# Will this change to a Trainium2 kernel pass its check?

The kernel runs 4 model parts in a row (lintf, samvit, mingru, tinystar) on the 8 cores of one Trainium2 chip. It is written with Tile and Bass and kept as a source tree under src/, which a build step joins into one file. The check builds it, runs it in the instruction-level simulator with the race detector on, and compares the outputs with a reference. The source before the change passes.

## The change

~~~diff
--- a/src/common/exchange.py
+++ b/src/common/exchange.py
@@ -10,12 +10,19 @@
 def _track(p, arrived, n, dst, sent, m, src):
     p.foreign += [(arrived, n, dst), (sent, m, src)]
     return Sent(Mark(sent, m), Mark(arrived, n))
+def flat(marks):
+    if isinstance(marks, (list, tuple)):
+        return [m for part in marks for m in flat(part)]
+    return [] if marks is None else [marks]
 def _broadcast(p, name, dst, src, ready, **how):
     arrived, sent = _semaphores(p, name)
-    pool = p.pool.after(ready).engine
+    pool, last = p.nc.gpsimd, flat(ready)
+    p.pool.after(last[:-1])
     if not p.entered:
         how["bir_kernel_barrier"], p.entered = GROUP, True
     trigger = pool.remote_dma_broadcast_einops(dst, src, remote_sem=arrived, local_sem=sent, **how)
+    if last:
+        trigger.wait_op(last[-1].sem, last[-1].count, "sem-ge")
     return _track(p, arrived, trigger.ins.remote_sem_inc(), dst, sent, pool.remote_dma_broadcast_local_sem_inc, src)
 def gather(p, name, every, mine, ready):
     return _broadcast(p, name, every, mine, ready, repeat="R p f -> S p R f")
--- a/src/common/norm.py
+++ b/src/common/norm.py
@@ -9,6 +9,13 @@
 def centred(p, out, x, mean, root, mark):
     rows = x.shape[0]
     return p.dve.after(mark).tensor_scalar(out, x, mean[:rows, 0:1], root[:rows, :], ALU.subtract, ALU.mult)
+def centred_halves(p, out, pair, mean, root, shift, mark):
+    rows = out.shape[0]
+    low = p.dve.after(mark).tensor_scalar(out[:, 0:512], pair[:, 0, :], mean[:rows, 0:1], root[:rows, :], ALU.subtract, ALU.mult)
+    m = p.pool.after(mark).tensor_tensor(shift[:rows, :], mean[:rows, 0:1], root[:rows, :], ALU.mult)
+    m = p.pool.after(m).tensor_scalar(shift[:rows, :], shift[:rows, :], -1.0, None, ALU.mult)
+    high = p.act.after(m).activation(out[:, 512:768], pair[:, 1, 0:256], FN.Identity, bias=shift[:rows, :], scale=root[:rows, :])
+    return [low, high]
 def mean_square(p, x, junk, total, root, eps, ready):
     rows, n = x.shape[0], x.shape[1]
     m = p.act.after(ready).activation(junk, x, FN.Square, accum_out=total[:rows, :])
--- a/src/common/stream.py
+++ b/src/common/stream.py
@@ -14,13 +14,15 @@
     def add(self, batches):
         self.order += batches
     def through(self, name, after=None):
-        if after is not None:
-            self.nc.sync.wait_ge(after.sem, after.count)
+        self.hold(after)
         while True:
             batch = self.order.pop(0)
             self.issue(batch)
             if batch.name == name:
                 return
+    def hold(self, mark):
+        if mark is not None:
+            self.nc.sync.wait_ge(mark.sem, mark.count)
     def issue(self, batch):
         slot = self.issued % RING
         self.issued += 1
--- a/src/lintf/attend.py
+++ b/src/lintf/attend.py
@@ -26,6 +26,7 @@
     t, rows = p.t, p.t("l.rows")
     ones = p.pool.memset(t("l.v")[:, :, 64:65], 1.0)
     biases = [p.ident_ready, p.stream.mark("l.rows")]
+    spin(p, 6, 3)
     kb, vb = p.bank[2], p.bank[3]
     k = chain(p, kb.ap, rows_by(t("l.hT"), t("l.wk"), ALL) + [bias_row(p, rows, C.ROW_K, ALL, 128)], [hT, biases, p.stream.mark("l.wk")])
     v = chain(p, vb.ap, rows_by(t("l.hT"), t("l.wv"), ALL) + [bias_row(p, rows, C.ROW_V, ALL, 128)], [p.stream.mark("l.wv")])
@@ -40,9 +41,10 @@
         lo = (h % 2) * 64
         lane = p.pe.after(kv)
         m = (lane if h == 7 else lane.quiet).matmul(out[lo : lo + 64, h // 2, :], t("l.k")[:, h * 64 : h * 64 + 64], t("l.v")[:, h, :], start=True, stop=True)
-    return p.dve.after(m).tensor_copy(t("l.mine"), out)
+    bank.free = p.dve.after(m).tensor_copy(t("l.mine"), out)
+    return bank.free
 def stage(p):
-    spin(p, 6, 5, p.ident_ready)
+    spin(p, 6, 10, p.ident_ready)
     hT = norm(p)
     kv = keys_values(p, hT)
     return kv[0], share(p, kv)
--- a/src/lintf/mix.py
+++ b/src/lintf/mix.py
@@ -3,6 +3,7 @@
 from src.common.mm import bias_col, bias_row, chain, cols_by, rows_by
 from src.common.turn import bf16, turn
 from src.common.vectors import FOUR
+from src.common.warm import spin
 from src.lintf import config as C
 ALL = slice(0, 512)
 RESIDUAL = 7
@@ -44,6 +45,7 @@
 def stage(p, k, states):
     q = queries(p, k)
     residual(p)
+    spin(p, 4, 7)
     state = summed(p, states)
     mT = ratio(p, q, state)
     return chain(p, p.bank[RESIDUAL].ap, rows_by(p.t("l.mT"), p.t("l.wo"), ALL), [mT, p.stream.mark("l.wo")], part="next")
--- a/src/samvit/attend.py
+++ b/src/samvit/attend.py
@@ -7,6 +7,7 @@
 from src.common.warm import spin
 from src.samvit import config as C
 EVEN, ODD = 5, 6
+Q_BANKS, K_BANKS = (2, 3, 7), (0, 1, 2)
 def prepare(p):
     t = p.t
     p.act.engine.preload_act_table(FN.Exp)
@@ -34,20 +35,18 @@
     return marks
 def project(p, hT):
     t, cols = p.t, p.t("s.cols")
-    qb, kb, vb = p.bank[2], p.bank[3], p.bank[4]
+    vb = p.bank[4]
     for j in range(3):
         s = slice(j * 128, j * 128 + 128)
-        q = chain(p, qb.ap[:, s], cols_by(t("s.hT"), t("s.wq"), s), hT)
-    for j in range(3):
-        s = slice(j * 128, j * 128 + 128)
-        k = chain(p, kb.ap[:, s], cols_by(t("s.hT"), t("s.wk"), s))
+        qb, kb = p.bank[Q_BANKS[j]], p.bank[K_BANKS[j]]
+        q = chain(p, qb.ap[:, 0:128], cols_by(t("s.hT"), t("s.wq"), s), [hT, qb.free])
+        q = p.dve.after(q).tensor_scalar(t("s.qT")[:, j, :], qb.ap[:, 0:128], cols[:, C.BIAS_Q + j : C.BIAS_Q + j + 1], C.SCALE, ALU.add, ALU.mult)
+        k = chain(p, kb.ap[:, 0:128], cols_by(t("s.hT"), t("s.wk"), s), kb.free)
+        k = p.act.after(k).activation(t("s.kT")[:, j, :], kb.ap[:, 0:128], FN.Identity, bias=cols[:, C.BIAS_K + j : C.BIAS_K + j + 1])
+        qb.free, kb.free = q, k
     v = chain(p, vb.ap[:, 0:384], rows_by(t("s.hT"), t("s.wv"), slice(0, 384)) + [bias_row(p, t("s.rows"), C.ROW_V, slice(0, 384), 128)])
-    for j in range(3):
-        s = slice(j * 128, j * 128 + 128)
-        q = p.dve.after(q).tensor_scalar(t("s.qT")[:, j, :], qb.ap[:, s], cols[:, C.BIAS_Q + j : C.BIAS_Q + j + 1], C.SCALE, ALU.add, ALU.mult)
-        k = p.act.after(k).activation(t("s.kT")[:, j, :], kb.ap[:, s], FN.Identity, bias=cols[:, C.BIAS_K + j : C.BIAS_K + j + 1])
     v = p.dve.after(v).tensor_copy(t("s.v"), vb.ap[:, 0:384].rearrange("p (h f) -> p h f", h=6))
-    qb.free, kb.free, vb.free = q, k, v
+    vb.free = v
     return [q, k], v
 def stage(p, side):
     return project(p, norm(p, side))
--- a/src/samvit/loads.py
+++ b/src/samvit/loads.py
@@ -9,7 +9,7 @@
     halves = i("w_o").rearrange("(a k p) n -> a p k n", a=2, p=128)
     pick = lambda a: halves[bass.ds(a, 1), :, :, :].rearrange("a p k n -> (a p) k n")
     up, down = tiled(i("w_up")), i("w_down").rearrange("(k p) n -> p k n", p=128)
-    return [
+    first = [
         Batch("s.vec", wide_loads([i(n) for n in C.WIDE], t("s.wide")) + tall_loads([i(n) for n in C.TALL], t("s.tall"))),
         Batch("s.rows", wide_loads([i(n) for n in C.ROWS], t("s.rows"))),
         Batch("s.hank", [(t("s.hank"), bass.AP(i("pos_bias").tensor, 384, [[1, 128], [1023, 6], [1, 128]]))]),
@@ -19,6 +19,8 @@
         Batch("s.own", [(t("s.own"), pick(half))]),
         Batch("s.far", [(t("s.far"), pick(1 - half))]),
         *[Batch(f"s.up{c}", [(t("s.up")[:, 2 * c : 2 * c + 2, :], up[:, 2 * c : 2 * c + 2, :])]) for c in range(3)],
+    ]
+    return first, [
         *[Batch(f"s.down{c}", [(t("s.down")[:, 6 * c : 6 * c + 6, :], down[:, 6 * c : 6 * c + 6, :])]) for c in range(2)],
     ]
 
--- a/src/samvit/mlp.py
+++ b/src/samvit/mlp.py
@@ -1,7 +1,7 @@
 from src.common.gelu import up_gelu
 from src.common.isa import ALU, FN
 from src.common.mm import bias_row, chain
-from src.common.norm import centred, statistics
+from src.common.norm import centred_halves, statistics
 from src.common.turn import bf16, scaled, turn
 from src.common.vectors import SIX
 from src.common.warm import spin
@@ -26,7 +26,7 @@
     t, cols = p.t, p.t("s.cols")
     row = p.pairs[RESIDUAL][:, :, :].rearrange("p a f -> p (a f)")[:, 0:768]
     root = statistics(p, row, C.COLS, t("stat"), t("mean"), t("root")[:, 0:1], C.EPS, x1)
-    xn = centred(p, t("s.xn"), row, t("mean"), t("root")[:, 0:1], root)
+    xn = centred_halves(p, t("s.xn"), p.pairs[RESIDUAL][:, :, :], t("mean"), t("root")[:, 0:1], t("root")[:, 1:2], root)
     turned = turn(p, t("s.xn"), (0, 6), (SIX[0:3], SIX[3:6]), xn)
     marks = []
     for lane, bank, m0, first in ((p.dve, 0, turned[0], 0), (p.act, 6, turned[1], 3)):
--- a/src/schedule.py
+++ b/src/schedule.py
@@ -25,55 +25,55 @@
 from src.tinystar import total as t_total
 PLAN = [*consts.PLAN, *slots.PLAN, *l_plan.PLAN, *s_plan.PLAN, *m_plan.PLAN, *t_plan.PLAN]
 def fill(p, core):
+    first, second = s_loads.batches(p, core)
     m_own, m_late = m_loads.batches(p)
     vec, kn, vn, t_first, t_late = t_loads.batches(p, core)
-    for batches in (l_loads.batches(p), s_loads.batches(p, core), m_own, [vec, kn], m_late, t_first, [vn], t_late):
+    for batches in (first, [kn], second, m_own, m_late, [vec], t_first, [vn], t_late):
         p.stream.add(batches)
 def run(tc, ins, outs):
     with ExitStack() as stack, tc.manual_schedule():
         p = Program(tc, ins, outs, PLAN, stack)
         t, nc = p.t, p.nc
-        fill(p, nc.sync.partition_id())
+        p.stream.add(l_loads.batches(p))
         side = nc.vector.snap(nc.vector.partition_id() // 4)
         p.gathered = slots.gathered(p)
         with p.section("lintf"):
             p.stream.through("l.up0")
+            fill(p, nc.sync.partition_id())
             consts.make(p)
             k, mine = l_attend.stage(p)
             states = exchange.gather(p, "states", t("l.states"), t("l.mine").rearrange("p j f -> p (j f)"), mine)
             p.stream.through("s.own", after=states.here)
             y = l_mlp.stage(p, l_mix.stage(p, k, states))
             rows = exchange.swap(p, "rows", t("l.pair")[:, 0, :], t("l.pair")[:, 1, :], y)
-            p.stream.through("s.down0", after=rows.here)
+            p.stream.through("t.kn", after=rows.here)
+        with p.section("samvit_early"):
+            s_attend.prepare(p)
         with p.section("samvit"):
-            s_attend.prepare(p)
             qk, v = s_attend.stage(p, side)
-            exchange.gather(p, "y0", p.gathered["y0"], t("l.pair")[:, 1, :], v)
             m_windows.prepare(p)
             mT = s_scores.stage(p, qk, v)
             heads = exchange.swap(p, "heads", t("s.other"), t("s.mT").rearrange("p j r -> p (j r)"), mT)
-            p.stream.through("m.gate", after=heads.here)
+            p.stream.through("m.wo", after=heads.here)
             s_mlp.early(p, mT)
             part = s_mlp.stage(p, heads)
             halves = exchange.scatter(p, "halves", t("s.halves"), t("s.part"), part, "R (m S j) c -> S (R m j) c", m=4, j=4)
-            p.stream.through("m.up", after=halves.here)
+            p.stream.through("m.gate", after=halves.here)
         with p.section("mingru"):
             m_scan.prepare(p)
+            t_keys.turn(p, range(0, 12), (4, 5, 6, 7), t_keys.double(p))
             piece, y1 = m_windows.stage(p, None)
             pieces = exchange.gather(p, "pieces", t("m.pieces"), t("m.piece").rearrange("p k r -> p (k r)"), piece)
-            p.stream.through("t.wv", after=pieces.here)
-            t_keys.turn(p, range(0, 8), (0, 1), t_keys.double(p))
-            warm.spin(p, 1, 7)
+            p.stream.through("m.up", after=pieces.here)
+            warm.spin(p, 1, 9)
             g = m_scan.stage(p, pieces)
             trail = exchange.scatter(p, "trail", t("m.gT"), t("m.g"), g)
+            exchange.gather(p, "y0", p.gathered["y0"], t("l.pair")[:, 1, :], None)
             exchange.gather(p, "y1", p.gathered["y1"], t("m.y1"), y1)
             p.stream.through("t.down", after=trail.here)
             m_mlp.early(p)
-            t_keys.turn(p, range(8, 12), (0, 1))
-            warm.spin(p, 1, 4)
+            warm.spin(p, 1, 6)
             m_mlp.stage(p, trail)
-        outputs.by_rank(p, p.outs[0], p.gathered["y0"])
-        outputs.by_fours(p, p.outs[1], p.gathered["y1"], 0, 16, 0)
         with p.section("tinystar"):
             t_query.prepare(p)
             q, kv = t_query.stage(p)
@@ -81,6 +81,10 @@
             h2 = t_mlp.project(p, mT)
             h2s = exchange.gather(p, "h2s", t("t.h2s"), t("t.h2T").rearrange("p k r -> p (k r)"), h2)
             exchange.gather(p, "y2", p.gathered["y2"], t("m.y2"), h2)
+            p.stream.hold(h2s.here)
+        outputs.by_rank(p, p.outs[0], p.gathered["y0"])
+        outputs.by_fours(p, p.outs[1], p.gathered["y1"], 0, 16, 0)
+        with p.section("tinystar_mlp"):
             shares = exchange.scatter(p, "shares", t("t.shares"), t("t.part"), t_mlp.stage(p, h2s), "R p (S c) -> S p R c")
             exchange.gather(p, "all", t("t.all"), t("t.y"), t_total.stage(p, shares))
         outputs.by_fours(p, p.outs[2], p.gathered["y2"], 7, 3, 0)
--- a/src/tinystar/mlp.py
+++ b/src/tinystar/mlp.py
@@ -1,7 +1,7 @@
 from src.common.gelu import up_gelu
 from src.common.isa import ALU, FN
 from src.common.mm import bias_row, chain, rows_by
-from src.common.norm import centred, statistics
+from src.common.norm import centred_halves, statistics
 from src.common.vectors import SIX
 from src.tinystar import config as C
 from src.tinystar.residual import B, PAIR, banks
@@ -12,7 +12,7 @@
         x1 = chain(p, out, rows_by(t("t.mT"), t("t.wo"), C.COLS[c]), [mT, p.stream.mark("t.wo")], part="next")
     row = p.pairs[PAIR][:B, :, :].rearrange("p a f -> p (a f)")[:, 0:768]
     root = statistics(p, row, C.COLS, t("stat"), t("mean"), t("root")[:, 0:1], C.EPS, x1)
-    xn = centred(p, t("t.xn"), row, t("mean"), t("root")[:, 0:1], root)
+    xn = centred_halves(p, t("t.xn"), p.pairs[PAIR][:B, :, :], t("mean"), t("root")[:, 0:1], t("root")[:, 1:2], root)
     m, src = turned(p, t("t.xn"), SIX, 1, xn)
     p.dve.tensor_scalar(t("t.eighth"), t("t.rows")[0:2, :], 0.125, None, ALU.mult)
     h2 = affine(p, t("t.h2T"), src, C.TILES_M, C.GAIN_M, C.BIAS_M, m)
~~~

## Review

The change touches exchanges, DMA batch order, PSUM banks and warm-up spins. Which files make up src/?

~~~text
$ wc -l src/*
    1 src/NAME
  206 src/build.py
   51 src/common/arena.py
   18 src/common/consts.py
    9 src/common/elu.py
   32 src/common/exchange.py
   17 src/common/gelu.py
    8 src/common/isa.py
   38 src/common/lanes.py
   16 src/common/mm.py
   16 src/common/norm.py
    7 src/common/outputs.py
   50 src/common/program.py
   16 src/common/slots.py
   46 src/common/stream.py
   20 src/common/turn.py
   34 src/common/vectors.py
    8 src/common/warm.py
   48 src/lintf/attend.py
    9 src/lintf/config.py
   19 src/lintf/loads.py
   49 src/lintf/mix.py
   33 src/lintf/mlp.py
   36 src/lintf/plan.py
   16 src/main.py
    7 src/mingru/config.py
   15 src/mingru/loads.py
   37 src/mingru/mlp.py
   47 src/mingru/plan.py
   27 src/mingru/scan.py
   29 src/mingru/windows.py
   53 src/samvit/attend.py
   13 src/samvit/config.py
   23 src/samvit/loads.py
   53 src/samvit/mlp.py
   43 src/samvit/plan.py
   48 src/samvit/scores.py
   88 src/schedule.py
   73 src/tinystar/attend.py
   12 src/tinystar/config.py
   15 src/tinystar/keys.py
   42 src/tinystar/loads.py
   31 src/tinystar/mlp.py
   55 src/tinystar/plan.py
   61 src/tinystar/query.py
   11 src/tinystar/residual.py
    5 src/tinystar/total.py
 1591 total
~~~

The listing shows 47 files and 1591 lines, with the shared helpers in src/common. What does src/common/exchange.py do with readiness marks and the pool queue before the change?

~~~text
$ cat -n src/common/exchange.py | sed -n '1,32p'
1	from concourse.replica_groups import get_cc_xor_peer_info
2	from src.common.isa import GROUP
3	from src.common.lanes import Mark
4	CORES_PER_NODE = 128
5	class Sent:
6	    def __init__(self, here, there):
7	        self.here, self.there = here, there
8	def _semaphores(p, name):
9	    return [p.tc.alloc_semaphore(f"{name}_{end}", fresh=True) for end in ("in", "out")]
10	def _track(p, arrived, n, dst, sent, m, src):
11	    p.foreign += [(arrived, n, dst), (sent, m, src)]
12	    return Sent(Mark(sent, m), Mark(arrived, n))
13	def _broadcast(p, name, dst, src, ready, **how):
14	    arrived, sent = _semaphores(p, name)
15	    pool = p.pool.after(ready).engine
16	    if not p.entered:
17	        how["bir_kernel_barrier"], p.entered = GROUP, True
18	    trigger = pool.remote_dma_broadcast_einops(dst, src, remote_sem=arrived, local_sem=sent, **how)
19	    return _track(p, arrived, trigger.ins.remote_sem_inc(), dst, sent, pool.remote_dma_broadcast_local_sem_inc, src)
20	def gather(p, name, every, mine, ready):
21	    return _broadcast(p, name, every, mine, ready, repeat="R p f -> S p R f")
22	def scatter(p, name, out, mine, ready, pattern="R p S f -> S p R f", **sizes):
23	    return _broadcast(p, name, out, mine, ready, rearrange=pattern, sizes=sizes or None)
24	def swap(p, name, theirs, mine, ready):
25	    arrived, sent = _semaphores(p, name)
26	    pool = p.nc.gpsimd
27	    for arm in pool.switch_core_id(n=CORES_PER_NODE):
28	        peer = get_cc_xor_peer_info(arm.logical, 4)
29	        pool.wait_ge(ready.sem, ready.count)
30	        pool.remote_dma(theirs, mine, remote_sem=arrived, local_sem=sent, pid=peer.peer_pid, routing_id=peer.peer_routing_id, dma_engine_mask=peer.peer_dma_mask)
31	    n = bin(peer.peer_dma_mask).count("1")
32	    return _track(p, arrived, n, theirs, sent, n, mine)
~~~

The listing shows a 38-line src/common/lanes.py beside the exchange helper. How do after, engine and quiet place waits and increments?

~~~text
$ cat -n src/common/lanes.py | sed -n '1,38p'
1	EPOCH = [0]
2	class Mark:
3	    def __init__(self, sem, count):
4	        self.sem, self.count, self.epoch = sem, count, EPOCH[0]
5	class Quiet:
6	    def __init__(self, lane):
7	        self.lane = lane
8	    def __getattr__(self, op):
9	        return lambda *args, **how: self.lane.issue(op, False, args, how)
10	class Lane:
11	    def __init__(self, name, engine, sem):
12	        self.name, self.engine, self.sem = name, engine, sem
13	        self.quiet = Quiet(self)
14	        self.begin()
15	    def begin(self):
16	        self.count, self.covered, self.seen, self.touched = 0, True, {}, {}
17	    def after(self, *marks):
18	        for m in marks:
19	            if isinstance(m, (list, tuple)):
20	                self.after(*m)
21	            elif m is not None and m.epoch == EPOCH[0] and self.seen.get(id(m.sem), 0) < m.count:
22	                self.engine.wait_ge(m.sem, m.count)
23	                self.seen[id(m.sem)] = m.count
24	        return self
25	    def issue(self, op, marked, args, how):
26	        for a in (*args, *how.values()):
27	            tensor = getattr(a, "tensor", None)
28	            if tensor is not None and tensor.name not in self.touched:
29	                self.touched[tensor.name] = a
30	        inst = getattr(self.engine, op)(*args, **how)
31	        self.covered = marked
32	        if not marked:
33	            return None
34	        inst.then_inc(self.sem, 1)
35	        self.count += 1
36	        return Mark(self.sem, self.count)
37	    def __getattr__(self, op):
38	        return lambda *args, **how: self.issue(op, True, args, how)
~~~

The listing shows a 50-line src/common/program.py. How are sections, banks, pairs and foreign semaphores handled there?

~~~text
$ cat -n src/common/program.py | sed -n '1,50p'
1	from contextlib import contextmanager
2	from src.common.arena import Arena
3	from src.common.lanes import EPOCH, Lane
4	from src.common.stream import Stream
5	class Bank:
6	    def __init__(self, ap):
7	        self.ap, self.free = ap, None
8	class Program:
9	    def __init__(self, tc, ins, outs, plan, stack):
10	        self.tc, self.nc = tc, tc.nc
11	        nc = tc.nc
12	        self.ins = {k: v[tuple(slice(None) for _ in v.shape)] for k, v in ins.items()}
13	        self.outs = [v[:, :] for v in outs]
14	        engines = dict(pe=nc.tensor, act=nc.scalar, dve=nc.vector, pool=nc.gpsimd)
15	        self.lanes = {k: Lane(k, e, tc.alloc_semaphore("lane_" + k)) for k, e in engines.items()}
16	        self.pe, self.act, self.dve, self.pool = (self.lanes[k] for k in engines)
17	        self.arena = Arena(tc, plan, stack)
18	        self.pairs = self.arena.pairs
19	        self.bank = [Bank(self.pairs[i // 2][:, i % 2, :]) for i in range(8)]
20	        self.stream = Stream(self)
21	        self.entered = False
22	    def t(self, name):
23	        return self.arena.ap(name)
24	    @contextmanager
25	    def section(self, name):
26	        done = {}
27	        EPOCH[0] += 1
28	        with self.tc.tile_critical(name=name, done=done):
29	            for lane in self.lanes.values():
30	                lane.begin()
31	            for bank in self.bank:
32	                bank.free = None
33	            self.stream.begin()
34	            self.finished, self.foreign = {}, []
35	            yield
36	            self.stream.finish(done)
37	            for sem, count, ap in self.foreign:
38	                done.setdefault((sem, count), []).append(whole(ap))
39	            for lane in self.lanes.values():
40	                assert lane.covered, f"{name}: the last instructions of {lane.name} raise nothing"
41	                if lane.count:
42	                    late = [whole(a) for n, a in lane.touched.items() if n not in self.finished]
43	                    done.setdefault((lane.sem, lane.count), []).extend(late)
44	            for tensor, mark in self.finished.values():
45	                done.setdefault((mark.sem, mark.count), []).append(tensor)
46	    def finish(self, ap, mark):
47	        self.finished[ap.tensor.name] = (whole(ap), mark)
48	def whole(ap):
49	    t = ap.tensor
50	    return t[tuple(slice(None) for _ in t.shape)]
~~~

Exchange marks are Mark objects; the lane skips marks of an older epoch or counts already seen, and the section resets lanes and bank.free. The y0 gather now reads l.pair much later. Does src/common/slots.py place it, and who shares its bytes until when?

~~~text
$ cat -n src/common/slots.py | sed -n '1,16p'
1	from src.common.arena import pack
2	from src.common.isa import BF16
3	PLAN = pack("recv", 0, ("l_attend", "t_sum"), [
4	    ("l.states", (128, 8, 260), BF16),
5	    ("l.pair", (128, 2, 512), BF16),
6	    ("s.other", (128, 384), BF16),
7	    ("s.halves", (128, 768), BF16),
8	    ("m.pieces", (128, 8, 192), BF16),
9	    ("m.gT", (128, 8, 40), BF16),
10	    ("t.h2s", (128, 8, 72), BF16),
11	    ("t.shares", (96, 8, 96), BF16),
12	    ("t.all", (96, 8, 96), BF16),
13	])
14	OUTPUTS = {"y0": (128, 8, 512), "y1": (64, 8, 768), "y2": (40, 8, 512)}
15	def gathered(p):
16	    return {n: p.nc.dram_tensor("gathered_" + n, list(s), BF16)[:, :, :] for n, s in OUTPUTS.items()}
~~~

The projections of samvit are rewritten onto other banks. The scores stage follows the projections and shares the PSUM banks. Which banks does src/samvit/scores.py use, and which waits does it place?

~~~text
$ cat -n src/samvit/scores.py | sed -n '1,48p'
1	from src.common.isa import ALU, FN, X
2	from src.common.turn import bf16
3	from src.samvit.attend import EVEN, ODD
4	MIX = 7
5	def scores(p, par, qk):
6	    t, lo, bank = p.t, par * 64, p.bank[(EVEN, ODD)[par]]
7	    for j in range(3):
8	        lane = p.pe.after(qk)
9	        m = (lane if j == 2 else lane.quiet).matmul(bank.ap[:, j * 128 : j * 128 + 128], t("s.qT")[lo : lo + 64, j, :], t("s.kT")[lo : lo + 64, j, :], start=False, stop=True, skip_group_check=True)
10	    return m
11	def softmax(p, par, m):
12	    t, bank = p.t, p.bank[(EVEN, ODD)[par]]
13	    s = bank.ap[:, 0:384].rearrange("p (j r) -> p j r", j=3)
14	    top, total, pr = t("s.top")[:, par, :], t("s.sum")[:, par, :], t("s.pr")[:, par, :, :]
15	    m = p.dve.after(m).tensor_reduce(top, s, X, ALU.max, negate=True)
16	    for j in range(3):
17	        m = p.act.after(m).activation(pr[:, j, :], s[:, j, :], FN.Exp, bias=top[:, j : j + 1], accum_out=total[:, j : j + 1])
18	    bank.free = m
19	    return m
20	def normalise(p, par, m):
21	    t = p.t
22	    total, pr = t("s.sum")[:, par, :], t("s.pr")[:, par, :, :]
23	    m = p.dve.after(m).reciprocal(total, total)
24	    marks = [p.dve.after(m).tensor_scalar(pr[:, j, :], pr[:, j, :], total[:, j : j + 1], None, ALU.mult) for j in range(3)]
25	    return marks
26	def mixed(p, par, marks, v):
27	    t, lo, bank = p.t, par * 64, p.bank[par]
28	    dst = bf16(bank)[:, 0:384].rearrange("p (j r) -> p j r", j=3)
29	    for j in range(3):
30	        lane = p.pe.after(marks[j], bank.free)
31	        m = (lane if j == 2 else lane.quiet).transpose(dst[:, j, :], t("s.pr")[:, par, j, :], t("ident"))
32	    if par == 0:
33	        m = p.dve.after(m).tensor_copy(t("s.prT")[:, par, :, :], dst)
34	    else:
35	        m = p.act.after(m).copy(t("s.prT")[:, par, :, :], dst)
36	    bank.free = m
37	    return m
38	def stage(p, qk, v):
39	    t, out = p.t, p.bank[MIX].ap[:, 0:384].rearrange("p (j r) -> p j r", j=3)
40	    raw = [scores(p, par, qk) for par in range(2)]
41	    raised = [softmax(p, par, raw[par]) for par in range(2)]
42	    turned = [mixed(p, par, normalise(p, par, raised[par]), v) for par in range(2)]
43	    for par in range(2):
44	        for j in range(3):
45	            lane = p.pe.after(turned[par], v, p.bank[MIX].free)
46	            last = par == 1 and j == 2
47	            m = (lane if last else lane.quiet).matmul(out[par * 64 : par * 64 + 64, j, :], t("s.v")[:, 2 * j + par, :], t("s.prT")[:, par, j, :], start=True, stop=True)
48	    return p.dve.after(m).tensor_copy(t("s.mT"), out)
~~~

Hazards of the change: banks of lintf spins, banks 0, 1, 2, 7 in project, banks 4 to 7 of the key turn, root[:, 1:2], late y0, wait_op. Which banks does src/mingru/windows.py use?

~~~text
$ cat -n src/mingru/windows.py | sed -n '1,29p'
1	from src.common.isa import ALU, FN
2	from src.common.mm import chain
3	from src.common.turn import bf16, turn
4	from src.common.vectors import FOUR
5	from src.mingru import config as C
6	N = C.OWN
7	def prepare(p):
8	    t, ident = p.t, p.t("ident")
9	    p.pool.tensor_tensor(t("m.fold"), ident[:, 0:64], ident[:, 64:128], ALU.add)
10	    p.pool.tensor_copy(t("m.order")[:, 0 : C.CRIT], ident[:N, C.REST : C.ROWS])
11	    p.pool.tensor_copy(t("m.order")[:, C.CRIT : C.ROWS], ident[:N, 0 : C.REST])
12	def stage(p, halves):
13	    t, fold, src = p.t, p.t("m.fold"), p.t("s.halves")
14	    low, twin, high = p.bank[0], p.bank[1], p.bank[2]
15	    a = chain(p, low.ap[:N, :], [(fold, src[:, 0:512])], halves)
16	    b = chain(p, twin.ap[:N, :], [(fold, src[:, 0:512])])
17	    c = chain(p, high.ap[:N, 0:256], [(fold, src[:, 512:768])])
18	    y = p.dve.after(a).tensor_copy(t("m.y1")[:, 0:512], low.ap[:N, :])
19	    total, root = t("m.total")[:, 0:1], t("m.total")[:, 1:2]
20	    s = p.act.after(b).activation(t("m.junk"), twin.ap[:N, :], FN.Square, accum_out=total)
21	    s = p.dve.after(s).tensor_scalar(root, total, 1.0 / C.WIDTH, C.EPS, ALU.mult, ALU.add)
22	    s = p.pool.after(s).tensor_tensor(root, root, t("half")[:N, :], ALU.pow)
23	    xn = p.dve.after(y, s).scalar_tensor_tensor(t("m.xn"), t("m.y1")[:, 0:512], root, t("m.ga"), ALU.mult, ALU.mult)
24	    c = p.act.after(c).copy(t("m.y1")[:, 512:768], high.ap[:N, 0:256])
25	    (m,) = turn(p, t("m.xn"), (3,), (FOUR,), xn)
26	    turned = bf16(p.bank[3])[:, 0 : 4 * N].rearrange("p (k r) -> p k r", k=4)
27	    piece = p.dve.after(m).tensor_copy(t("m.piece"), turned[:, :, 0 : C.SENT])
28	    low.free, twin.free, high.free, p.bank[3].free = y, s, c, piece
29	    return piece, c
~~~

The key turn of all 12 sequences now stands ahead of the windows, on banks 4 to 7; before, sequences 0 to 7 were turned between windows and scan, and 8 to 11 after the scan. Which banks does src/mingru/scan.py use, and does it respect their free marks?

~~~text
$ cat -n src/mingru/scan.py | sed -n '1,27p'
1	from src.common.isa import ALU, FN
2	from src.common.mm import chain
3	from src.common.vectors import columns
4	from src.mingru import config as C
5	def prepare(p):
6	    t = p.t
7	    p.act.engine.preload_act_table(FN.Silu)
8	    m = columns(p, t("m.cols")[:, 0:2], [(t("m.vec"), [slice(0, 128)])], 7, None, p.act)
9	    p.pool.after(m).tensor_scalar(t("m.cols")[:, 2:3], t("m.cols")[:, 1:2], C.SHIFT, 0.5, ALU.add, ALU.mult)
10	def stage(p, pieces):
11	    t, cols = p.t, p.t("m.cols")
12	    f, u, y = (p.bank[b].ap[:, 0 : C.LENGTH] for b in (4, 5, 6))
13	    x = t("m.pieces").rearrange("p r (k m j) -> p k m r j", k=4, j=4)
14	    over = lambda w: [(w[:, k, :], x[:, k, 0:10, :, :]) for k in range(4)]
15	    mf, mu, my = chain(p, f, over(t("m.wf")), [pieces.there, p.stream.mark("m.wf", "m.wu", "m.wy"), [p.bank[b].free for b in (4, 5, 6)]]), chain(p, u, over(t("m.wu"))), chain(p, y, over(t("m.wy")))
16	    th, keep, feed, trail, side = (t("m." + n) for n in ("th", "keep", "feed", "trail", "side"))
17	    a = p.act.after(mf).activation(th, f, FN.Tanh, bias=cols[:, 2:3], scale=0.5)
18	    k = p.dve.after(a).tensor_scalar(keep, th, 0.5, 0.5, ALU.mult, ALU.add)
19	    b = p.pool.after(a).tensor_scalar(feed, th, -0.5, 0.5, ALU.mult, ALU.add)
20	    d = p.dve.after(mu, b).scalar_tensor_tensor(feed, u, cols[:, 0:1], feed, ALU.add, ALU.mult)
21	    s = p.act.after(my).activation(side, y, FN.Silu)
22	    d = p.dve.after(k, d).tensor_tensor_scan(trail, keep, feed, 0.0, ALU.mult, ALU.add)
23	    split = lambda x, first, n: x[:, first : first + 8 * n].rearrange("p (m s j) -> p s m j", s=8, j=4)
24	    for c, (dst, first, n) in enumerate(((slice(0, C.CRIT), 8 * C.REST, C.CRIT), (slice(C.CRIT, C.ROWS), 0, C.REST))):
25	        out = t("m.g")[:, :, dst].rearrange("p s (m j) -> p s m j", j=4)
26	        m = p.dve.after(d, s).tensor_tensor(out, split(trail, first, n), split(side, first, n), ALU.mult)
27	    return m
~~~

The scan waits on free of banks 4, 5, 6. In src/tinystar/keys.py, what do double and turn read and write, and which lanes do they use?

~~~text
$ cat -n src/tinystar/keys.py | sed -n '1,15p'
1	from src.common.turn import bf16
2	def turn(p, seqs, banks, ready=None):
3	    t = p.t
4	    for n, b in enumerate(seqs):
5	        bank = p.bank[banks[n % len(banks)]]
6	        dst = bf16(bank)[:, 0:384]
7	        for i in range(3):
8	            lane = p.pe.after(ready, bank.free)
9	            src = t("t.kn")[:, b, 2 * i : 2 * i + 2, :].rearrange("p j e -> p (j e)")
10	            m = (lane if i == 2 else lane.quiet).transpose(dst[:, i * 128 : i * 128 + 128], src, t("ident"))
11	        out = t("t.kT")[:, b, :, :].rearrange("p i n -> p (i n)")
12	        bank.free = p.dve.after(m).tensor_copy(out, dst) if n % 2 else p.act.after(m).copy(out, dst)
13	def double(p):
14	    t = p.t
15	    return p.dve.tensor_copy(t("t.kn")[64:128, :, 5, :], t("t.kn")[0:64, :, 5, :])
~~~

windows uses banks 0 to 3; the scan waits on free of banks 4, 5, 6 and columns takes bank 7. The key turn leaves bank 7 with a free mark the scan does not wait on. Which banks and waits does src/mingru/mlp.py use?

~~~text
$ cat -n src/mingru/mlp.py | sed -n '1,37p'
1	from src.common.isa import ALU, FN
2	from src.common.mm import bias_row, chain, rows_by
3	from src.common.norm import mean_square
4	from src.common.turn import bf16, turn
5	from src.common.vectors import FOUR
6	from src.common.warm import spin
7	from src.mingru import config as C
8	ALL = slice(0, 512)
9	RESIDUAL = 7
10	RING = ((1, 2), (3, 4), (5, 6))
11	def residual(p):
12	    return p.bank[RESIDUAL].ap[: C.ROWS, :]
13	def early(p):
14	    t = p.t
15	    chain(p, residual(p), [(t("m.order"), t("m.y1")[:, 0:512]), bias_row(p, t("m.rows"), 0, ALL, C.ROWS)], p.bank[RESIDUAL].free, part="first")
16	def stage(p, trail):
17	    t, rows = p.t, C.ROWS
18	    x1 = chain(p, residual(p), rows_by(t("m.gT"), t("m.wo"), ALL), [trail.there, p.stream.mark("m.wo")], part="next")
19	    spin(p, 1, 6)
20	    root = t("root")[:, 0:1]
21	    m = mean_square(p, residual(p), t("m.xn2"), t("root")[:, 1:2], root, C.EPS, x1)
22	    xn = p.dve.after(m).scalar_tensor_tensor(t("m.xn2"), residual(p), root[:rows, :], t("m.gm"), ALU.mult, ALU.mult)
23	    (m,) = turn(p, t("m.xn2"), (0,), (FOUR,), xn)
24	    h2 = p.dve.after(m).tensor_copy(t("m.h2T"), bf16(p.bank[0])[:, 0 : 4 * rows].rearrange("p (k r) -> p k r", k=4))
25	    hid = []
26	    for c, (gb, ub) in enumerate(RING):
27	        for b, w in ((gb, t("m.gate")), (ub, t("m.up"))):
28	            for n in range(4):
29	                j = 4 * c + n
30	                m = chain(p, p.bank[b].ap[:, n * rows : n * rows + rows], [(w[:, k, j * 128 : j * 128 + 128], t("m.h2T")[:, k, :]) for k in range(4)], [h2, p.stream.mark("m.gate", "m.up"), p.bank[b].free])
31	            if b == gb:
32	                view = lambda bank: bank.ap[:, 0 : 4 * rows].rearrange("p (n r) -> p n r", n=4)
33	                g = p.act.after(m).activation(t("m.sg")[:, 4 * c : 4 * c + 4, :], view(p.bank[gb]), FN.Silu)
34	        hid.append(p.dve.after(m, g).tensor_tensor(t("m.hid")[:, 4 * c : 4 * c + 4, :], view(p.bank[ub]), t("m.sg")[:, 4 * c : 4 * c + 4, :], ALU.mult))
35	    steps = [(t("m.hid")[:, j, :], t("m.down")[:, j, :], hid[j // 4], p.stream.mark("m.down")) for j in range(12)]
36	    m = chain(p, residual(p), steps, xn, part="next")
37	    return p.dve.after(m).tensor_copy(t("m.y2"), residual(p))
~~~

columns is called with bank 7 and norm uses root. Over src/common, which lines touch a bank, free or root?

~~~text
$ grep -rnE 'bank|free|root|def columns|def gelu|def up_|def by_|dma_start|return m|after\(' src/common
src/common/mm.py:4:        lane = p.pe.after(ready, marks)
src/common/mm.py:6:    return m
src/common/turn.py:2:def bf16(bank, rows=128):
src/common/turn.py:3:    return bank.ap.bitcast(BF16)[:rows, :]
src/common/turn.py:4:def turn(p, src, banks, tiles, ready):
src/common/turn.py:7:    for b, ks in zip(banks, tiles):
src/common/turn.py:8:        dst = bf16(p.bank[b])
src/common/turn.py:11:            lane = p.pe.after(ready, p.bank[b].free)
src/common/turn.py:14:    return marks
src/common/turn.py:18:            return lane.after(mark).tensor_scalar(out, src, gain, None, ALU.mult)
src/common/turn.py:19:        return lane.after(mark).tensor_scalar(out, src, gain, bias, ALU.mult, ALU.add)
src/common/turn.py:20:    return lane.after(mark).activation(out, src, FN.Identity, bias=0.0 if bias is None else bias, scale=gain)
src/common/norm.py:2:def statistics(p, x, chunks, stat, mean, root, eps, ready):
src/common/norm.py:5:        m = dve.after(ready).bn_stats(stat[:rows, i, :], x[:, c])
src/common/norm.py:6:    m = dve.after(m).bn_aggr(mean[:rows, :], stat[:rows, : len(chunks), :])
src/common/norm.py:7:    m = dve.after(m).tensor_scalar(root[:rows, :], mean[:rows, 1:2], eps, None, ALU.add)
src/common/norm.py:8:    return p.pool.after(m).tensor_tensor(root[:rows, :], root[:rows, :], p.t("half")[:rows, :], ALU.pow)
src/common/norm.py:9:def centred(p, out, x, mean, root, mark):
src/common/norm.py:11:    return p.dve.after(mark).tensor_scalar(out, x, mean[:rows, 0:1], root[:rows, :], ALU.subtract, ALU.mult)
src/common/norm.py:12:def mean_square(p, x, junk, total, root, eps, ready):
src/common/norm.py:14:    m = p.act.after(ready).activation(junk, x, FN.Square, accum_out=total[:rows, :])
src/common/norm.py:15:    m = p.dve.after(m).tensor_scalar(root[:rows, :], total[:rows, :], 1.0 / n, eps, ALU.mult, ALU.add)
src/common/norm.py:16:    return p.pool.after(m).tensor_tensor(root[:rows, :], root[:rows, :], p.t("half")[:rows, :], ALU.pow)
src/common/warm.py:1:def spin(p, bank, count, after=None):
src/common/warm.py:4:    out = p.bank[bank].ap.rearrange("p (a n) -> p a n", a=4)
src/common/warm.py:6:        lane = p.pe.after(after, p.bank[bank].free)
src/common/warm.py:8:    return m
src/common/outputs.py:1:def by_rank(p, out, gathered):
src/common/outputs.py:2:    p.nc.sync.dma_start(out=out.rearrange("(r p) f -> p r f", p=128), in_=gathered)
src/common/outputs.py:3:def by_fours(p, out, gathered, first, count, at):
src/common/outputs.py:7:        p.nc.sync.dma_start(out=rows[first : first + count, j, :, :], in_=mine[at : at + count, j, :, :])
src/common/arena.py:21:        free = WIDTH[dtype]
src/common/arena.py:23:            free *= n
src/common/arena.py:24:        out.append((name, START[region] + at, free, shape, dtype, (STAGES.index(span[0]), STAGES.index(span[1]))))
src/common/arena.py:25:        at += (free + 31) // 32 * 32
src/common/stream.py:31:            engine.dma_start(out=dst, in_=src).then_inc(self.ring[slot], 16)
src/common/stream.py:35:        return mark
src/common/stream.py:40:        return mark
src/common/lanes.py:17:    def after(self, *marks):
src/common/lanes.py:20:                self.after(*m)
(68 lines in all)
~~~

The lintf spin on bank 4 is covered (share sets bank 4 free in the change), m_mlp.early waits on bank 7 free, root comes from pool. columns was not shown. Does lib show how the trigger is made and whether wait_op fits it?

~~~text
$ grep -rnE 'def (remote_dma_broadcast|wait_op|remote_dma_broadcast_einops|tile_critical|trigger_|_remote_dma)|trigger_dma|at most one wait|too many (sem|wait)' lib/concourse
(library or docs, not printed)
~~~

How remote_dma_broadcast_einops and wait_op work together stays open, as do the section boundary and the free mark of columns. What does the check say of the changed kernel, with these points open?

## Verdict

1. The change moves loads, key turns, the y0 gather and outputs, splits two sections, moves projections to other banks, and puts the last exchange wait on the trigger.
2. Placement: l.pair in recv is never shared, so the late y0 reads intact bytes.
3. Samvit projection: q uses banks 2, 3, 7 and k uses 0, 1, 2; each q and k chain is passed the free mark of its bank, and k of j=2 on bank 2 waits on q of j=0. Scores wait on bank 7.
4. Key turn on banks 4 to 7: scan.py line 15 waits on 4, 5, 6; mingru/mlp.py line 15 waits on 7. Windows use 0 to 3. That columns sets free on bank 7 is likely, but was not read.
5. Lintf spins: bank 4 now carries the mark of share.
6. centred_halves: root is made by pool after mean; act waits for pool; turn waits for both halves.
7. Old marks are skipped by epoch (lanes.py line 21); the done map of program.py must order them. The boundary code was not read: open.
8. Heaviest risk: wait_op on the trigger, with preparation ahead of the wait. This was not read and is open, but it is likely sound, since only the trigger moves data.

Forecast: passes.

## The check

~~~text
tile_stack_lintf_samvit_mingru_tinystar.py: 45 modules, 1456 lines
Relative error of output 0 in the simulator: 2.730e-03
Relative error of output 1 in the simulator: 4.127e-03
Relative error of output 2 in the simulator: 5.113e-03
Relative error of output 3 in the simulator: 6.109e-03
1 passed
~~~

## What the pass rests on

The changed kernel passed. Without the wait that _broadcast now attaches to the trigger, the states trigger could send l.mine early. Where does the simulator raise for uninitialized reads?

~~~text
$ grep -rnE 'uninitialized|potentially conflicting|RaceCondition' lib/concourse/bass_interp.py
(library or docs, not printed)
~~~

Which lines of the changed src/common/exchange.py hold the wait on the trigger?

~~~text
$ grep -rnE 'last|trigger|pool' src/common/exchange.py
19:    pool, last = p.nc.gpsimd, flat(ready)
20:    p.pool.after(last[:-1])
23:    trigger = pool.remote_dma_broadcast_einops(dst, src, remote_sem=arrived, local_sem=sent, **how)
24:    if last:
25:        trigger.wait_op(last[-1].sem, last[-1].count, "sem-ge")
26:    return _track(p, arrived, trigger.ins.remote_sem_inc(), dst, sent, pool.remote_dma_broadcast_local_sem_inc, src)
33:    pool = p.nc.gpsimd
34:    for arm in pool.switch_core_id(n=CORES_PER_NODE):
36:        pool.wait_ge(ready.sem, ready.count)
37:        pool.remote_dma(theirs, mine, remote_sem=arrived, local_sem=sent, pid=peer.peer_pid, routing_id=peer.peer_routing_id, dma_engine_mask=peer.peer_dma_mask)
~~~

Line 25 of exchange.py is the wait on the trigger; the grep of bass_interp.py did not show where an uninitialized read raises. What does the check report when lines 24 and 25 alone are removed?

Lines 24 and 25 of src/common/exchange.py put the wait for the last readiness mark on the trigger of each broadcast that is given a mark; the y0 gather is given None. For states that mark is the DVE copy into l.mine, and line 20 waits only for marks before the last, of which there are none. Without the wait the pool engine sends l.mine with no order to the DVE copy. The kernel should fail because the remote DMA reads l.mine while or before DVE writes it, with a data race reported by the race detector.

~~~diff
--- a/src/common/exchange.py
+++ b/src/common/exchange.py
@@ -21,8 +21,6 @@
     if not p.entered:
         how["bir_kernel_barrier"], p.entered = GROUP, True
     trigger = pool.remote_dma_broadcast_einops(dst, src, remote_sem=arrived, local_sem=sent, **how)
-    if last:
-        trigger.wait_op(last[-1].sem, last[-1].count, "sem-ge")
     return _track(p, arrived, trigger.ins.remote_sem_inc(), dst, sent, pool.remote_dma_broadcast_local_sem_inc, src)
 def gather(p, name, every, mine, ready):
     return _broadcast(p, name, every, mine, ready, repeat="R p f -> S p R f")
~~~

The build should succeed, and the run should stop in lintf with a RaceCondition on l.mine between the states broadcast and the DVE copy. An uninitialized read of l.mine is the less likely outcome.

~~~text
tile_stack_lintf_samvit_mingru_tinystar.py: 45 modules, 1454 lines
E   concourse.bass_interp.WorkerFailure: Worker process crashed during simulation: 1 (exit code 1), 2 (exit code 1), 3 (exit code 1), 4 (exit code 1), 5 (exit code 1), 6 (exit code 1), 7 (exit code 1), 8 (exit code 1)
E   Worker 1 raised RuntimeError: Attempt to read data for sbuf tensor timed_kernel/l.mine_270 (id: 64) accessed memory that's uninitialized [len(self.mem_ids) = 140]
E   caused by RuntimeError: in instruction I-273: OpDebugInfo(OpDebugInfoData { op_name: None, tensorizer_id: None, filename: Some("tile_stack_lintf_samvit_mingru_tinystar.py"), lineno: Some(245), bass_funcname: Some("common_exchange___broadcast"), kernel_name: Some("test_tile_stack_lintf_samvit_mingru_tinystar:timed_kernel"), 
E   (The other workers' errors are in this exception's `raised`, and on stderr.)
1 failed
~~~

## Why

In the changed src/common/exchange.py, _broadcast puts the wait for the last readiness mark on the trigger; for the states gather that mark is the DVE copy into l.mine. The changed kernel passed. With lines 24 and 25 removed, nothing in _broadcast holds that send for the copy, and worker 1 raised an uninitialized read of l.mine in _broadcast. The runs bear out this wait for l.mine alone; none isolates the new banks, the later y0 gather, the key turn or the section splits.

The verdict was right. The try slipped only in its forecast of a RaceCondition: the uninitialized read came instead.

The states broadcast held with a wait on the mark of the copy into l.mine, ahead of the call or on its trigger, and failed with neither.

Read before the verdict: src/common/exchange.py:1-32, src/common/lanes.py:1-38, src/common/program.py:1-50, src/common/slots.py:1-16, src/samvit/scores.py:1-48, src/mingru/windows.py:1-29, src/mingru/scan.py:1-27, src/tinystar/keys.py:1-15, src/mingru/mlp.py:1-37.
